# Will this change to a Trainium2 kernel pass its check?

The kernel runs 3 model parts in a row (gemma, jetmoe, whisper) on the 8 cores of one Trainium2 chip. It is written with Tile and Bass and kept as a source tree under src/, which a build step joins into one file. The check builds it, runs it in the instruction-level simulator with the race detector on, and compares the outputs with a reference. The source before the change passes.

## The change

~~~diff
--- a/src/common/plan.py
+++ b/src/common/plan.py
@@ -51,7 +51,7 @@
 DOWN_BANKS = ((0, 3), (3, 3), (6, 3), (9, 3), (12, 2), (14, 2))
 CUT_BANKS = ({"vector": 0, "scalar": 1}, {"vector": 2, "scalar": 3}, {"vector": 4}, {"scalar": 5})
 TURN_BANKS = ((6, 7), (6, 7), (0, 1), (4, 5))
-SUM_BANKS = ({"vector": 2, "scalar": 3}, {"vector": 6, "scalar": 7}, {"vector": 6}, {"scalar": 7})
+SUM_BANKS = ({"vector": 2, "scalar": 3}, {"vector": 6, "scalar": 7}, {"vector": 0}, {"scalar": 1})
 WHISPER_BANKS = {
     "b_qkv": 2, "columns": 5,
     "x_own": 3, "hT": (7, 5), "qk": 6, "v": 7, "qk_turned": 5, "qkc_turned": 7,
--- a/src/jetmoe/order.py
+++ b/src/jetmoe/order.py
@@ -7,7 +7,7 @@
 from src.common.plan import JETMOE
 from src.common.program import Layer
 from src.jetmoe.combine import collect, copy_sums, finish_sums, hand_on, send_rows, start_sums, store
-from src.jetmoe.config import BATCHES, BLOCKS_BEFORE, D, E, ND, OWN, TB
+from src.jetmoe.config import BATCHES, BLOCKS_BEFORE, D, E, N_GROUPS, ND, OWN, TB
 from src.jetmoe.dispatch import (
     evacuate_gathered, gather_tile, norm_scales, slot_scales, slot_scales_prepare, sum_squares, transpose_half,
 )
@@ -108,14 +108,16 @@
     k.rows_sent = k.ex.last_send
     yield
     k.ex.announce(shared)
+    for g in range(N_GROUPS):
+        start_sums(k, g)
     for i, groups in enumerate(BATCHES):
-        for g in groups:
-            start_sums(k, g)
         k.ex.announce(rows[i])
         for g in groups:
             finish_sums(k, g)
             copy_sums(k, g)
         hand_on(k, i)
+    k.handed_on = k.ex.last_send
+    yield
     k.ex.settle()
 def fallback(k):
     flag = k.nc.values_load(k.flag[:], min_val=0, max_val=N_CORES * E + E)
--- a/src/schedule.py
+++ b/src/schedule.py
@@ -48,6 +48,8 @@
     run(head, 1)
     run(tail, 1)
     head.send(j.rows_sent)
+    run(tail, 1)
+    head.send(j.handed_on)
     run(tail)
     run(head)
     jetmoe.fallback(j)
--- a/src/whisper/cross_kv.py
+++ b/src/whisper/cross_kv.py
@@ -4,7 +4,7 @@
 from src.common.plan import KV_BANKS
 from src.whisper.config import HF, NF, NK
 from src.whisper.vectors import vector_units
-ON_ACT = (1, 2)
+ON_ACT = (0,)
 def conflicts(pending, name):
     return pending[0] == "T" and name[0] != "T" and pending[1] == name[1]
 def kv_units(k):
--- a/src/whisper/loads.py
+++ b/src/whisper/loads.py
@@ -1,21 +1,21 @@
 from src.common.base import P
 from src.common.stream import in_steps, row, runs, tiles_of, whole
 from src.whisper.config import CW, D, IN_FLIGHT, LAST, LATE_IN_FLIGHT, NC, NF, NK, NM, UP
-def vectors(k):
-    k.space.lay(k, "first", rowsA=[2, D], b_qkv=[1, 3, CW], b_ck=[1, 320])
+def vectors(k, own):
+    k.space.lay(k, "first", rowsA=[2, D], b_qkv=[1, 3, CW], w_qkv=(3, own), b_ck=[1, 320])
     k.space.lay(k, "first", rowsB=[4, D], rowsO=[3, CW], b_cv=[1, 320], b_cq=[1, CW], b_up=[1, UP])
     def rows(tile, names):
         return [tile], [(tile[n : n + 1], row(k.ins[s][:])) for n, s in enumerate(names.split())]
     qkv = [k.b_qkv], [(k.b_qkv[:, n], row(k.ins["b_" + s][:])) for n, s in enumerate("qkv")]
-    first = [rows(k.rowsA, "g_a b_a"), qkv, rows(k.b_ck, "b_ck")]
     rest = [rows(k.rowsB, "g_c b_c g_m b_m"), rows(k.rowsO, "b_o b_co b_down")]
-    return first, [*rest, rows(k.b_cv, "b_cv"), rows(k.b_cq, "b_cq"), rows(k.b_up, "b_up")]
+    rest += [rows(k.b_cv, "b_cv"), rows(k.b_cq, "b_cq"), rows(k.b_up, "b_up")]
+    return [rows(k.rowsA, "g_a b_a"), qkv], rows(k.b_ck, "b_ck"), rest
 def load_early(k):
     ins = k.ins
     heads, own = (2, [P, 5, 320]), [P, NK, CW]
-    first, rest = vectors(k)
+    first, bias_k, rest = vectors(k, own)
     k.mem = [k.tile("first", "mem0", [P, D])]
-    k.space.lay(k, "first", w_ck=heads, w_qkv=(3, own))
+    k.space.lay(k, "first", w_ck=heads)
     k.mem += [k.tile("first", f"mem{f}", [P, D]) for f in range(1, NF)]
     k.space.lay(k, "first", w_cv=heads, w_cq=own)
     k.space.lay(k, "first", w_oO=[P, NC, CW], w_oC=[P, 2, CW])
@@ -26,14 +26,17 @@
         return k.mem[f], memr[:, f]
     def halves(tiles, src):
         return [(t, src[:, 5 * n : 5 * n + 5]) for n, t in enumerate(tiles)]
-    w_q, w_k, w_v = [(w, runs(ins["w_" + s], NK)) for w, s in zip(k.w_qkv, "qkv")]
+    w_qkv = [(w, runs(ins["w_" + s], NK)) for w, s in zip(k.w_qkv, "qkv")]
     mid = ins["w_o"][:, :].rearrange("(i r) c -> i r c", r=320)[:, 128:192].rearrange("i (s q) c -> i s (q c)", q=2)
     w_o = [([k.w_oO], [(k.w_oO[:, 0::2], wo[0:128]), (k.w_oO[:, 1::2], wo[192:320])])]
     w_o += [([k.w_oC], [(k.w_oC[:].rearrange("p q c -> p (q c)"), mid)])]
     w_cq = (k.w_cq, runs(ins["w_cq"], NK))
-    k.stream.load("whisper_k", [*first, *(whole(*load) for load in (mem(0), *halves(k.w_ck, wck)))])
-    k.frame_loads = [*(whole(*load) for load in (mem(1), mem(2), w_q, w_k, w_v)), *w_o, *rest]
+    k.stream.load("whisper_qkv", [*first, *(whole(*load) for load in w_qkv)])
+    k.k_loads = [bias_k, *(whole(*load) for load in (mem(0), *halves(k.w_ck, wck)))]
+    k.frame_loads = [*(whole(*load) for load in (mem(1), mem(2))), *w_o, *rest]
     k.next_loads = [whole(*load) for load in (mem(3), mem(4), mem(5), w_cq, *halves(k.w_cv, wcv))]
+def load_k(k, after):
+    k.stream.load("whisper_k", k.k_loads, after=after)
 def load_frames(k, after):
     k.stream.load("whisper_frames", k.frame_loads, after=after)
 def load_next(k):
--- a/src/whisper/order.py
+++ b/src/whisper/order.py
@@ -14,7 +14,7 @@
 from src.whisper.cross_query import (
     cross_q, cross_q_products, cross_q_tiles, cross_qc_tile, fold_cq, spread_cq, swap_cq,
 )
-from src.whisper.loads import load_early, load_frames, load_last, load_late, load_next
+from src.whisper.loads import load_early, load_frames, load_k, load_last, load_late, load_next
 from src.whisper.mlp import exchange_partials, final_residual, fold_up, gather_output, mlp, reduce_columns
 from src.whisper.plan import core_registers, remote_tiles
 from src.whisper.project import co_projection, o_projection, residual, residual_columns
@@ -36,24 +36,24 @@
     k.remote = remote_tiles(k)
     load_early(k)
     rows_sent = yield
-    load_frames(k, rows_sent)
+    load_k(k, rows_sent)
     k.nc.scalar.preload_act_table_set("natural_log_exp_and_others")
     make_zeros(k, "first")
-    keep_warm(k, 9, 7)
     core_registers(k)
     constants(k)
     k.background = Background(k, kv_units(k), conflicts)
     k.lnA, out = feature_columns(k, k.rowsA, "early", "lnA", "columns", F32)
     out()
     qkv_bias(k)
+    keep_warm(k, 5, 7)
     k.ex = Exchange(k.net, [tile[:] for tile in k.remote], sends=20, lanes=1, tally=True)
+    handed_on = yield
+    load_frames(k, handed_on)
     k.ex.everyone(k.hello[:], k.second[:], repeat="R p q -> S (R p) q")
-    k.background.run("T00 T01 k_bias K00a K01a K00b K01b")
+    k.background.run("T00 T01 k_bias")
     k.background.settle()
     yield
     k.ex.settle()
-    k.background.run("T10 T11 T20 K10 K11")
-    k.background.settle()
 def connect(k, handed):
     (x,) = handed.columns(D)
     k.x = x[0:T, :]
@@ -64,7 +64,7 @@
     ln1_normalize(k)
     load_late(k, after=k.mark["x"])
     ln1_transpose(k)
-    warm(4, 4)
+    run("K00 K01")
     out = residual_columns(k)
     project_qkv(k, 0)
     project_qkv(k, 1)
@@ -75,11 +75,11 @@
     drip(k)
     project_qkv(k, 2)
     self_transposes(k)
-    run("M0 T21")
+    run("T10 T11 T20")
     self_scores(k, 0)
     self_scores(k, 1)
     evacuate_v(k)
-    run("T30 K20 K21 T31")
+    run("K10 K11 M0 T21")
     warm(1, 0)
     self_softmax(k, 0)
     self_softmax(k, 1)
@@ -88,12 +88,12 @@
     self_mix(k, (0, 1))
     gather_mixO(k)
     drip(k)
-    run("T40")
+    run("T30 K20 K21")
     self_transposes_c(k)
-    run("K30")
+    run("T31 T40")
     self_scores(k, 2)
     self_softmax(k, 2)
-    run("K31")
+    run("K30")
     self_mix_transpose(k, (2,))
     warm(1, 4)
     self_mix(k, (2,))
@@ -103,7 +103,7 @@
     run = k.background.run
     row_tables(k)
     late_constants(k)
-    run("own")
+    run("own K31")
     k.background.settle()
     k.res1 = residual(k, k.xb, 4, 0, "res1")
     o_projection(k, lambda: run("T41 M2"), lambda: run("norms"))
--- a/src/whisper/vectors.py
+++ b/src/whisper/vectors.py
@@ -63,7 +63,7 @@
             nc.tensor.matmul(ps[:, n : n + 1], lhsT=k.b_ck[:, 192 * n : 192 * n + 128], rhs=one, start=True, stop=True)
         for lo in (0, 64):
             nc.tensor.matmul(ps[lo : lo + 64, 2:3], lhsT=k.b_ck[:, 128:192], rhs=one, start=True, stop=True)
-        return lambda: copy(nc, "vector", k.b_ckf[:], ps[:])
+        return lambda: copy(nc, "scalar", k.b_ckf[:], ps[:])
     def norms():
         k.lnB, out = feature_columns(k, k.rowsB, "work", "lnB", bank())
         return out
~~~

## Review

The diff changes ON_ACT from (1, 2) to (0,) in src/whisper/cross_kv.py, and src/whisper/order.py reorders the units named K, T and M that this file appears to make. Which engine, bank and tile does each unit use, and what does the conflicts function compare?

~~~text
$ cat -n src/whisper/cross_kv.py | sed -n '1,75p'
1	from src.common.base import ALU, BF16, F32, P, ts
2	from src.common.evacuate import copy, shifted
3	from src.common.matmul import accumulate, turn
4	from src.common.plan import KV_BANKS
5	from src.whisper.config import HF, NF, NK
6	from src.whisper.vectors import vector_units
7	ON_ACT = (1, 2)
8	def conflicts(pending, name):
9	    return pending[0] == "T" and name[0] != "T" and pending[1] == name[1]
10	def kv_units(k):
11	    nc = k.nc
12	    k.space.lay(k, "memT", memT=[P, NK, HF])
13	    k.space.lay(k, "remote", kn=[P, 2 * HF], kco=[P, HF], vn=[P, NF, 320])
14	    k.space.lay(k, "remote", F32, b_ckf=[P, 3])
15	    k.kv_banks = list(KV_BANKS)
16	    def bank():
17	        k.kv_banks.append(k.kv_banks.pop(0))
18	        return k.kv_banks[-1]
19	    def frames(f):
20	        return slice(128 * f, 128 * f + 128)
21	    def transpose(f, half):
22	        def unit():
23	            pt = k.bank("memT", [P, 5, 128], BF16, turn=half)
24	            blocks = [k.mem[f][:, 5 * half + a :: NK] for a in range(5)]
25	            k.last = turn(nc, [pt[:, a, :] for a in range(5)], blocks, k.const.ident)
26	            dst = k.memT[:, 5 * half : 5 * half + 5, frames(f)]
27	            return lambda: copy(nc, "scalar" if half or f in ON_ACT else "vector", dst, pt[:])
28	        return unit
29	    def k_heads(f, n):
30	        cell = {}
31	        dst, bias = k.kn[:, HF * n + 128 * f : HF * n + 128 * f + 128], k.b_ckf[:, n : n + 1]
32	        cols = slice(192 * n, 192 * n + 128)
33	        def multiply(half):
34	            pairs = [(k.w_ck[half][:, a, cols], k.memT[:, 5 * half + a, frames(f)]) for a in range(5)]
35	            k.last = accumulate(nc, cell["ps"][:], pairs, start=half == 0, stop=half == 1)
36	        def first():
37	            cell["ps"] = k.bank(bank(), [P, 128])
38	            multiply(0)
39	        def second():
40	            multiply(1)
41	            return lambda: shifted(nc, "scalar" if n or f in ON_ACT else "vector", dst, cell["ps"][:], bias)
42	        def whole():
43	            first()
44	            return second()
45	        return first, second, whole
46	    def k_middle(f):
47	        def unit():
48	            ps = k.bank(bank(), [P, 128])
49	            for a in range(NK):
50	                for b in range(2):
51	                    nc.tensor.matmul(
52	                        ps[ts(b, 64), :], lhsT=k.w_ck[a // 5][:, a % 5, 128:192], rhs=k.memT[:, a, frames(f + b)],
53	                        start=a == 0, stop=a == NK - 1,
54	                    )
55	            def out():
56	                for b in range(2):
57	                    shifted(nc, "scalar", k.kco[0:64, frames(f + b)], ps[ts(b, 64), :], k.b_ckf[ts(b, 64), 2:3])
58	            return out
59	        return unit
60	    def v_frames(f):
61	        cell = {}
62	        def multiply(half):
63	            pairs = [(k.memT[:, 5 * half + a, frames(f)], k.w_cv[half][:, a, :]) for a in range(5)]
64	            k.last = accumulate(nc, cell["ps"][:], pairs, start=half == 0, stop=half == 1)
65	        def first():
66	            cell["ps"] = k.bank(bank(), [P, 320])
67	            multiply(0)
68	        def second():
69	            ps = cell["ps"]
70	            multiply(1)
71	            return lambda: nc.vector.tensor_tensor(out=k.vn[:, f, :], in0=ps[:], in1=k.b_cvb[:], op=ALU.add)
72	        return [first, second]
73	    k_bias, norms, own, v_bias = vector_units(k, bank)
74	    units = dict(k_bias=k_bias, norms=norms, own=own, v_bias=v_bias)
75	    for f in range(NF):
~~~

The units shown return their PSUM copy as a closure, except the first halves in k_heads and v_frames, which return nothing: transposes use the named bank memT with turn=half (line 23), products take rotating banks from KV_BANKS (lines 15 to 18), and ON_ACT picks scalar or vector at lines 27 and 41; conflicts only pairs T with non-T of the same frame. Following KV_BANKS and SUM_BANKS from the diff into src/common/plan.py: which banks do these and memT occupy, and where do the tiles lie?

~~~text
$ cat -n src/common/plan.py | sed -n '1,80p'
1	from src.common.arena import check_apart
2	CONST = (210688, 2304)
3	GEMMA = {
4	    "h2": (0, 18432),
5	    "hid0": (18432, 18432),
6	    "hid1": (36864, 18432),
7	    "hid2": (55296, 18432),
8	    "hid3": (73728, 18432),
9	    "wo": (92160, 9216),
10	    "wr": (101376, 9216),
11	    "w0": (110592, 24576),
12	    "w1": (135168, 24576),
13	    "w2": (159744, 24576),
14	    "keep": (184320, 26368),
15	}
16	GEMMA_Y = (162176, 18432)
17	JETMOE = {
18	    "ring": (0, 90112),
19	    "hs_all": (90112, 11264),
20	    "mine2": (105472, 1024),
21	    "mine0": (159744, 1536),
22	    "xT": (110592, 16384),
23	    "recv": (126976, 8192),
24	    "rows": (135168, 8064),
25	    "ws": (143232, 11264),
26	    "early": (154496, 5248),
27	    "x": (162176, 18432),
28	    "late": (180608, 3712),
29	    "keep": (184320, 23808),
30	    "next": (208128, 2560),
31	}
32	DENSE = {"w": (110592, 24576), "hid": (143232, 11264), "x": (188416, 19712)}
33	WHISPER = {
34	    "remote": (0, 32768),
35	    "first": (32768, 57344),
36	    "memT": (90112, 15360),
37	    "late": (106496, 28672),
38	    "early": (135168, 8064),
39	    "wide": (143232, 15744),
40	    "work": (180608, 27520),
41	    "x": (208128, 2560),
42	}
43	GEMMA_BANKS = {
44	    "xT": (0, 1, 6), "rot": 7, "k": 2, "v": 3, "q": (4, 5),
45	    "scores": 6, "turned": 1, "mix": 7,
46	    "gain": (2, 3), "y": (2, 3), "row_y": 1, "row_x": 1, "sum_y": 0, "sum_x": 6, "x1T": 0, "r2": 6,
47	    "w_gate": (4, 2), "w_up": (5, 3),
48	    "w_gate_piped": (0, 2, 4), "w_up_piped": (1, 3, 5),
49	    "y2": (6, 5), "row_z": (0, 0, 0, 1), "sum_z": (7, 2, 7, 0),
50	}
51	DOWN_BANKS = ((0, 3), (3, 3), (6, 3), (9, 3), (12, 2), (14, 2))
52	CUT_BANKS = ({"vector": 0, "scalar": 1}, {"vector": 2, "scalar": 3}, {"vector": 4}, {"scalar": 5})
53	TURN_BANKS = ((6, 7), (6, 7), (0, 1), (4, 5))
54	SUM_BANKS = ({"vector": 2, "scalar": 3}, {"vector": 6, "scalar": 7}, {"vector": 6}, {"scalar": 7})
55	WHISPER_BANKS = {
56	    "b_qkv": 2, "columns": 5,
57	    "x_own": 3, "hT": (7, 5), "qk": 6, "v": 7, "qk_turned": 5, "qkc_turned": 7,
58	    "self_scores": (6, 5, 7), "self_P": 6, "self_mix": 5,
59	    "project": (5, 6), "gram": 7,
60	    "memT": (0, 1),
61	    "cq_rows": 0, "cq_gb": 5, "cq": 7, "cq_turned": 7, "cqc": 5,
62	    "scores": (0, 3), "P": (0, 1, 3, 4), "norm": 0, "mix": 2, "mix_c": 5,
63	    "up_gb": 4, "x2_turned": 7, "up": (0, 1, 2, 3, 4), "ln3": 6, "down": (7, 5, 0), "reduce": 4,
64	}
65	KV_BANKS = [2, 3, 4]
66	KV_BANKS_BESIDE_SCORES = [6, 7]
67	check_apart([JETMOE[r] for r in ("ws", "early", "late")], [GEMMA[r] for r in ("hid0", "h2", "wo")])
68	check_apart([WHISPER[r] for r in ("first", "memT", "early")], [JETMOE[r] for r in ("recv", "ws", "keep")])
69	check_apart([JETMOE[r] for r in ("mine0", "mine2")], [*DENSE.values(), *(WHISPER[r] for r in WHISPER)])
70	check_apart([WHISPER[r] for r in ("remote", "first", "memT", "early")], DENSE.values())
71	check_apart([JETMOE["x"], JETMOE["next"]], [*DENSE.values(), *(WHISPER[r] for r in WHISPER if r != "x")])
72	assert GEMMA_Y == JETMOE["x"] and JETMOE["next"] == WHISPER["x"]
~~~

Whisper region early and JetMoE region rows share bytes 135168 to 143232 (lines 24 and 38), remote and first lie in JetMoE's ring (lines 18, 34, 35), and memT uses banks 0 and 1, which SUM_BANKS entries 2 and 3 would now also take. From the diff's hunk in src/jetmoe/order.py: in what order do JetMoE's tail and its yields run?

~~~text
$ cat -n src/jetmoe/order.py | sed -n '60,139p'
60	    transpose_half(k, b, 1, "scalar")
61	    gather_tile(k, b)
62	def last_tiles(k):
63	    sum_squares(k, 0)
64	    gather_tile(k, 2)
65	    transpose_half(k, 2, 0, "vector")
66	    transpose_half(k, 2, 1, "scalar")
67	    sum_squares(k, 1)
68	    norm_scales(k, 0)
69	    gather_tile(k, 3)
70	    for b in (2, 3):
71	        sum_squares(k, b)
72	    for h in range(2):
73	        transpose_half(k, 3, h, "vector")
74	    norm_scales(k, 1)
75	def connect(k):
76	    remote = [k.hs_all[:], k.sx[0:OWN, :], k.x_next[:], *(tile[:] for tile in k.y_recv)]
77	    k.ex = Exchange(k.net, remote, sends=3 + len(BATCHES) + 2, lanes=len(BATCHES) + 1)
78	def before_routed(k):
79	    shared_products(k, 0)
80	    hs = [shared_activate(k, 0)]
81	    shared_products(k, 1)
82	    slot_scales_prepare(k)
83	    slot_scales(k)
84	    hs.append(shared_activate(k, 1))
85	    evacuate_gathered(k, (ND - 1,))
86	    shared_products(k, 2)
87	    shared_turn(k, 0, hs[0])
88	    evacuate_gathered(k, range(0, 4))
89	    shared_turn(k, 1, hs[1])
90	    hs.append(shared_activate(k, 2))
91	    evacuate_gathered(k, range(4, BLOCKS_BEFORE))
92	    shared_products(k, 3)
93	    shared_turn(k, 2, hs[2])
94	def routed(k):
95	    p = k.pipe
96	    keep_own_rows(k)
97	    gate_section(k, p)
98	    sent = shared_gather_send(k)
99	    load_window_starts(k)
100	    up_start_section(k, p)
101	    for arrival in sent:
102	        k.ex.announce(arrival)
103	    up_section(k, p)
104	    down_section(k, p)
105	def combine(k):
106	    shared = shared_rows_exchange(k)
107	    rows = [send_rows(k, i) for i in range(len(BATCHES))]
108	    k.rows_sent = k.ex.last_send
109	    yield
110	    k.ex.announce(shared)
111	    for i, groups in enumerate(BATCHES):
112	        for g in groups:
113	            start_sums(k, g)
114	        k.ex.announce(rows[i])
115	        for g in groups:
116	            finish_sums(k, g)
117	            copy_sums(k, g)
118	        hand_on(k, i)
119	    k.ex.settle()
120	def fallback(k):
121	    flag = k.nc.values_load(k.flag[:], min_val=0, max_val=N_CORES * E + E)
122	    with k.tc.If(flag > 0):
123	        recompute_dense(k)
124	def open_root(k):
125	    k.ex_root = Exchange(k.net, [k.y[:]], sends=len(BATCHES) * TB, lanes=len(BATCHES), stream="root")
126	def collections(k):
127	    return [lambda i=i, b=b: collect(k, i, b) for b in range(TB) for i in range(len(BATCHES))]
128	def collected(k):
129	    k.ex_root.root_arrived([k.y[:]])
130	    look_back(k.nc, [k.y])
131	    return [lambda _, b=b: store(k, b) for b in range(TB)]
132	def handed(k):
133	    return Handed([k.x_next[:]])
~~~

From the diff's hunk in src/whisper/order.py: where does each Whisper unit run?

~~~text
$ cat -n src/whisper/order.py | sed -n '24,100p'
24	)
25	from src.whisper.vectors import constants, feature_columns, late_constants, more_constants, qkv_bias, row_tables
26	class Whisper(Layer):
27	    def __init__(self, program):
28	        super().__init__(program, "whisper", Space(program.arena, "whisper", WHISPER, WHISPER_BANKS))
29	        self.mark = {}
30	        self.oT = None
31	        self.drips = []
32	def drip(k, n=1):
33	    for _ in range(min(n, len(k.drips))):
34	        k.drips.pop(0)()
35	def prepare(k):
36	    k.remote = remote_tiles(k)
37	    load_early(k)
38	    rows_sent = yield
39	    load_frames(k, rows_sent)
40	    k.nc.scalar.preload_act_table_set("natural_log_exp_and_others")
41	    make_zeros(k, "first")
42	    keep_warm(k, 9, 7)
43	    core_registers(k)
44	    constants(k)
45	    k.background = Background(k, kv_units(k), conflicts)
46	    k.lnA, out = feature_columns(k, k.rowsA, "early", "lnA", "columns", F32)
47	    out()
48	    qkv_bias(k)
49	    k.ex = Exchange(k.net, [tile[:] for tile in k.remote], sends=20, lanes=1, tally=True)
50	    k.ex.everyone(k.hello[:], k.second[:], repeat="R p q -> S (R p) q")
51	    k.background.run("T00 T01 k_bias K00a K01a K00b K01b")
52	    k.background.settle()
53	    yield
54	    k.ex.settle()
55	    k.background.run("T10 T11 T20 K10 K11")
56	    k.background.settle()
57	def connect(k, handed):
58	    (x,) = handed.columns(D)
59	    k.x = x[0:T, :]
60	    k.nc.scalar.preload_act_table_set("natural_log_exp_and_others")
61	    load_next(k)
62	def self_attention(k):
63	    run, warm = k.background.run, partial(keep_warm, k)
64	    ln1_normalize(k)
65	    load_late(k, after=k.mark["x"])
66	    ln1_transpose(k)
67	    warm(4, 4)
68	    out = residual_columns(k)
69	    project_qkv(k, 0)
70	    project_qkv(k, 1)
71	    out()
72	    more_constants(k)
73	    evacuate_qk(k)
74	    swap_c(k)
75	    drip(k)
76	    project_qkv(k, 2)
77	    self_transposes(k)
78	    run("M0 T21")
79	    self_scores(k, 0)
80	    self_scores(k, 1)
81	    evacuate_v(k)
82	    run("T30 K20 K21 T31")
83	    warm(1, 0)
84	    self_softmax(k, 0)
85	    self_softmax(k, 1)
86	    self_mix_transpose(k, (0, 1))
87	    warm(1, 0)
88	    self_mix(k, (0, 1))
89	    gather_mixO(k)
90	    drip(k)
91	    run("T40")
92	    self_transposes_c(k)
93	    run("K30")
94	    self_scores(k, 2)
95	    self_softmax(k, 2)
96	    run("K31")
97	    self_mix_transpose(k, (2,))
98	    warm(1, 4)
99	    self_mix(k, (2,))
100	    gather_mixC(k)
~~~

The orders show that K00 and K01 now run just before residual_columns (new line 67), without a settle, and that the K and T units after them in self_attention run without a settle too. Hence the open hazard: copies still pending while another tile takes the bank. From the Background name at line 45: which file defines it, and where do the names x_own, columns, memT, start_sums and everyone occur?

~~~text
$ grep -rnE 'class Background|"x_own"|"columns"|SUM_BANKS|def (start_sums|finish_sums|copy_sums|hand_on|send_rows|everyone|announce|settle|keep_warm|residual_columns|bank|turn|accumulate|load)\(|last_send|core_barrier|"memT"|KV_BANKS|kv_banks' src
src/jetmoe/order.py:108:    k.rows_sent = k.ex.last_send
src/jetmoe/combine.py:5:from src.common.plan import SUM_BANKS
src/jetmoe/combine.py:7:def send_rows(k, i):
src/jetmoe/combine.py:11:    width, (_, at) = GROUPS[g][1] * P // len(SUM_BANKS[g]), in_batch(g)
src/jetmoe/combine.py:12:    for n, (name, b) in enumerate(SUM_BANKS[g].items()):
src/jetmoe/combine.py:14:def start_sums(k, g):
src/jetmoe/combine.py:20:def finish_sums(k, g):
src/jetmoe/combine.py:25:def copy_sums(k, g):
src/jetmoe/combine.py:28:def hand_on(k, i):
src/whisper/cross_kv.py:4:from src.common.plan import KV_BANKS
src/whisper/cross_kv.py:12:    k.space.lay(k, "memT", memT=[P, NK, HF])
src/whisper/cross_kv.py:15:    k.kv_banks = list(KV_BANKS)
src/whisper/cross_kv.py:16:    def bank():
src/whisper/cross_kv.py:17:        k.kv_banks.append(k.kv_banks.pop(0))
src/whisper/cross_kv.py:18:        return k.kv_banks[-1]
src/whisper/cross_kv.py:23:            pt = k.bank("memT", [P, 5, 128], BF16, turn=half)
src/whisper/order.py:6:from src.common.plan import KV_BANKS_BESIDE_SCORES, WHISPER, WHISPER_BANKS
src/whisper/order.py:46:    k.lnA, out = feature_columns(k, k.rowsA, "early", "lnA", "columns", F32)
src/whisper/order.py:131:    k.kv_banks[:] = KV_BANKS_BESIDE_SCORES
src/whisper/project.py:7:def residual_columns(k):
src/whisper/project.py:8:    pt = k.bank("x_own", [80, 2, T], BF16)
src/whisper/project.py:56:    k.mark[name + "s"] = k.ex.last_send
src/common/arena.py:19:    def bank(self, name, shape, dtype, bank):
src/common/arena.py:50:    def bank(self, role, shape, dtype=F32, turn=0):
src/common/stream.py:62:    def load(self, name, loads, after=None, flight=SLOTS, **how):
src/common/plan.py:36:    "memT": (90112, 15360),
src/common/plan.py:54:SUM_BANKS = ({"vector": 2, "scalar": 3}, {"vector": 6, "scalar": 7}, {"vector": 6}, {"scalar": 7})
src/common/plan.py:56:    "b_qkv": 2, "columns": 5,
src/common/plan.py:57:    "x_own": 3, "hT": (7, 5), "qk": 6, "v": 7, "qk_turned": 5, "qkc_turned": 7,
src/common/plan.py:60:    "memT": (0, 1),
src/common/plan.py:65:KV_BANKS = [2, 3, 4]
src/common/plan.py:66:KV_BANKS_BESIDE_SCORES = [6, 7]
src/common/plan.py:68:check_apart([WHISPER[r] for r in ("first", "memT", "early")], [JETMOE[r] for r in ("recv", "ws", "keep")])
src/common/plan.py:70:check_apart([WHISPER[r] for r in ("remote", "first", "memT", "early")], DENSE.values())
src/common/steps.py:17:class Background:
src/common/steps.py:29:    def settle(self):
src/common/matmul.py:3:def accumulate(nc, out, pairs, start=True, stop=True, raises=None, **how):
src/common/matmul.py:20:def turn(nc, outs, blocks, ident, raises=None):
src/common/matmul.py:41:def keep_warm(k, n, bank):
src/common/exchange.py:41:    def last_send(self):
(44 lines in all)
~~~

The grep placed Background in src/common/steps.py line 17, x_own in bank 3 through residual_columns at src/whisper/project.py lines 7 and 8, and start_sums at src/jetmoe/combine.py line 14. The lines printed of its 44 do not show where everyone is defined. From Background at steps.py line 17: how many copies stay pending after a run, and does conflicts flush T10 before a K unit that reads it?

~~~text
$ cat -n src/common/steps.py | sed -n '1,50p'
1	def run(steps, count=None):
2	    while count is None or count > 0:
3	        try:
4	            next(steps)
5	        except StopIteration:
6	            return
7	        if count is not None:
8	            count -= 1
9	def play(*steps):
10	    for step in steps:
11	        if callable(step):
12	            step()
13	        elif isinstance(step, tuple):
14	            run(*step)
15	        else:
16	            run(step)
17	class Background:
18	    def __init__(self, k, units, conflicts):
19	        self.k, self.units, self.conflicts = k, units, conflicts
20	        self.copy_out, self.pending, self.loads = None, "", []
21	    def run(self, names, load=1):
22	        for name in names.split():
23	            assert not (self.pending and self.conflicts(self.pending, name)), (self.pending, name)
24	            copy_out = self.units.pop(name)()
25	            self.settle()
26	            self.copy_out, self.pending = copy_out, name
27	            for _ in range(min(load, len(self.loads))):
28	                self.loads.pop(0)(self.k.last)
29	    def settle(self):
30	        if self.copy_out:
31	            self.copy_out()
32	        self.copy_out, self.pending = None, ""
33	    def load_rest(self, instruction):
34	        while self.loads:
35	            self.loads.pop(0)(instruction)
~~~

Background keeps one copy pending and emits it after the next unit's matmuls (lines 24 to 26); no T pair in the new order meets the assertion at line 23. Running K30 last before warm(1, 4) leaves its copy pending, so bank 4 is a hazard. From keep_warm, listed at src/common/matmul.py line 41: does it take a bank tile, and what does it write there?

~~~text
$ cat -n src/common/matmul.py | sed -n '1,50p'
1	from src.common.base import BF16, P
2	from src.common.evacuate import copy
3	def accumulate(nc, out, pairs, start=True, stop=True, raises=None, **how):
4	    pairs = list(pairs)
5	    for n, (lhsT, rhs) in enumerate(pairs):
6	        last = nc.tensor.matmul(out, lhsT, rhs, start=start and n == 0, stop=stop and n == len(pairs) - 1, **how)
7	        if raises is not None:
8	            raises[0].signal(last, *(raises[1] if n == len(pairs) - 1 else ()))
9	    return last
10	def accumulate_in_parts(nc, out, pairs, cuts):
11	    pairs, last = list(pairs), None
12	    for n, (lhsT, rhs) in enumerate(pairs):
13	        if n in cuts:
14	            yield last
15	        last = nc.tensor.matmul(out, lhsT, rhs, start=n == 0, stop=n == len(pairs) - 1)
16	def multiply_used(nc, out, lhsT, rhs, register, whole, **how):
17	    if not whole:
18	        out, rhs = out.shape_from_register(register), rhs.shape_from_register(register)
19	    return nc.tensor.matmul(out, lhsT, rhs, skip_group_check=True, **how)
20	def turn(nc, outs, blocks, ident, raises=None):
21	    for n, (out, block) in enumerate(zip(outs, blocks)):
22	        rows = block.shape[0]
23	        last = nc.tensor.transpose(out, block, ident[0:rows, 0:rows])
24	        if raises is not None:
25	            raises[0].signal(last, *(raises[1] if n == len(outs) - 1 else ()))
26	    return last
27	def multiply_out(k, engine, out, role, pairs, turns=0):
28	    ps = k.bank(role, list(out.shape), turn=turns)
29	    last = accumulate(k.nc, ps[:], pairs)
30	    copy(k.nc, engine, out, ps[:])
31	    return last
32	def turn_out(k, engine, out, role, blocks, turns=0):
33	    ps = k.bank(role, list(out.shape), BF16, turn=turns)
34	    turn(k.nc, [ps[:, n, :] for n in range(len(blocks))], blocks, k.const.ident)
35	    copy(k.nc, engine, out, ps[:])
36	def spread_row(nc, out, row, const):
37	    return nc.tensor.matmul(out, const.ones[0:1, 0 : out.shape[0]], row, start=True, stop=True)
38	def make_zeros(k, region, columns=512):
39	    k.zeros = k.tile(region, "zeros", [P, columns])
40	    k.nc.vector.memset(k.zeros[:], 0.0)
41	def keep_warm(k, n, bank):
42	    columns = k.zeros.shape[1]
43	    ps = k.bank(bank, [P, columns])
44	    for _ in range(n):
45	        k.nc.tensor.matmul(ps[:], k.zeros[:, 0:P], k.zeros[:], start=True, stop=True)
~~~

keep_warm takes a bank tile of its own and writes zeros with start=True (lines 43 to 45), so a K30 result still pending in its bank would meet a new tile there. From k.bank, listed at src/common/arena.py lines 19 and 50: does taking a bank release the earlier tile at that moment?

~~~text
$ cat -n src/common/arena.py | sed -n '1,75p'
1	from src.common.base import BF16, BYTES, F32, product
2	SBUF_BYTES = 212992
3	N_BANKS = 8
4	BANK_BYTES = 2048
5	def rounded(n, to=32):
6	    return (n + to - 1) // to * to
7	def overlap(a, b):
8	    return a[0] < b[0] + b[1] and b[0] < a[0] + a[1]
9	def check_apart(one, other):
10	    shared = [(a, b) for a in one for b in other if overlap(a, b)]
11	    assert not shared, shared
12	class Arena:
13	    def __init__(self, sbuf, psum):
14	        self.sbuf, self.psum, self.count = sbuf, psum, 0
15	    def place(self, name, shape, dtype, at):
16	        size = product(shape[1:]) * BYTES[dtype]
17	        assert 0 <= at and at + size <= SBUF_BYTES and at % 32 == 0, (name, at, size)
18	        return self.sbuf.tile(list(shape), dtype, name=name, offset=at)
19	    def bank(self, name, shape, dtype, bank):
20	        size = product(shape[1:]) * BYTES[dtype]
21	        assert bank * BANK_BYTES + size <= N_BANKS * BANK_BYTES, (name, bank, size)
22	        self.count += 1
23	        return self.psum.tile(list(shape), dtype, name=f"{name}_{self.count}", offset=bank * BANK_BYTES)
24	class Space:
25	    def __init__(self, arena, layer, regions, banks):
26	        self.arena, self.layer, self.regions, self.banks = arena, layer, regions, banks
27	        ranges = sorted(regions.values())
28	        for n, one in enumerate(ranges):
29	            check_apart([one], ranges[n + 1 :])
30	        assert sum(ranges[-1]) <= SBUF_BYTES, (layer, ranges[-1])
31	        self.used = dict.fromkeys(regions, 0)
32	    def tile(self, region, name, shape, dtype=BF16, at=None):
33	        first, size = self.regions[region]
34	        need = rounded(product(shape[1:]) * BYTES[dtype])
35	        if at is None:
36	            at = self.used[region]
37	            self.used[region] += need
38	        assert at + need <= size, (self.layer, region, name, at, need, size)
39	        return self.arena.place(f"{self.layer}_{name}", shape, dtype, first + at)
40	    def lay(self, owner, region, dtype=BF16, **shapes):
41	        for name, shape in shapes.items():
42	            if isinstance(shape, tuple):
43	                tiles = [self.tile(region, f"{name}{i}", shape[1], dtype) for i in range(shape[0])]
44	            else:
45	                tiles = self.tile(region, name, shape, dtype)
46	            setattr(owner, name, tiles)
47	    def free(self, *regions):
48	        for region in regions:
49	            self.used[region] = 0
50	    def bank(self, role, shape, dtype=F32, turn=0):
51	        banks = role if isinstance(role, int) else self.banks[role]
52	        if not isinstance(banks, int):
53	            banks = banks[turn % len(banks)]
54	        return self.arena.bank(f"{self.layer}_{role}", shape, dtype, banks)
~~~

Each bank call places a new PSUM tile at a fixed offset with no explicit release (lines 19 to 23), so these lines leave the order of overlapping tiles to Tile. The bank of K30 depends on how many units rotate KV_BANKS before it. From the names bank, units and run read in cross_kv.py and order.py: which units call bank() and in what order do they run, and how are K names mapped?

~~~text
$ grep -rnE 'bank\(\)|, bank\)|units\[|units\.|units \||run\("|warm\(|k_heads|v_frames\(|k_middle|\.pop\(|drips|def (k_bias|norms|own|v_bias)' src/whisper
src/whisper/cross_kv.py:16:    def bank():
src/whisper/cross_kv.py:17:        k.kv_banks.append(k.kv_banks.pop(0))
src/whisper/cross_kv.py:29:    def k_heads(f, n):
src/whisper/cross_kv.py:37:            cell["ps"] = k.bank(bank(), [P, 128])
src/whisper/cross_kv.py:46:    def k_middle(f):
src/whisper/cross_kv.py:48:            ps = k.bank(bank(), [P, 128])
src/whisper/cross_kv.py:60:    def v_frames(f):
src/whisper/cross_kv.py:66:            cell["ps"] = k.bank(bank(), [P, 320])
src/whisper/cross_kv.py:73:    k_bias, norms, own, v_bias = vector_units(k, bank)
src/whisper/cross_kv.py:76:        v = v_frames(f)
src/whisper/cross_kv.py:78:            units[f"T{f}{n}"] = transpose(f, n)
src/whisper/cross_kv.py:79:            for part, unit in zip(("a", "b", ""), k_heads(f, n)):
src/whisper/cross_kv.py:80:                units[f"K{f}{n}{part}"] = unit
src/whisper/cross_kv.py:81:            units[f"V{f}{n}"] = v[n]
src/whisper/cross_kv.py:83:            units[f"M{f}"] = k_middle(f)
src/whisper/order.py:31:        self.drips = []
src/whisper/order.py:33:    for _ in range(min(n, len(k.drips))):
src/whisper/order.py:34:        k.drips.pop(0)()
src/whisper/order.py:42:    keep_warm(k, 9, 7)
src/whisper/order.py:51:    k.background.run("T00 T01 k_bias K00a K01a K00b K01b")
src/whisper/order.py:55:    k.background.run("T10 T11 T20 K10 K11")
src/whisper/order.py:67:    warm(4, 4)
src/whisper/order.py:78:    run("M0 T21")
src/whisper/order.py:82:    run("T30 K20 K21 T31")
src/whisper/order.py:83:    warm(1, 0)
src/whisper/order.py:87:    warm(1, 0)
src/whisper/order.py:91:    run("T40")
src/whisper/order.py:93:    run("K30")
src/whisper/order.py:96:    run("K31")
src/whisper/order.py:98:    warm(1, 4)
src/whisper/order.py:106:    run("own")
src/whisper/order.py:109:    o_projection(k, lambda: run("T41 M2"), lambda: run("norms"))
src/whisper/order.py:111:    run("K40 T50 T51 K41 K50 K51 M4 v_bias")
src/whisper/order.py:114:    k.background.run("V%d0 V%d1" % (f, f))
src/whisper/order.py:126:    run("V00 V01 V10 V11")
src/whisper/order.py:152:    keep_warm(k, 1, 6)
src/whisper/order.py:156:    keep_warm(k, 1, 6)
src/whisper/order.py:162:    warm(6, 6)
src/whisper/order.py:164:    co_projection(k, lambda: warm(2, 3))
src/whisper/order.py:166:    assert not k.drips
(52 lines in all)
~~~

Counting from bank 2: if k_bias rotates once, the new order gives K00 3, K01 4, K10 2, K11 3, M0 4, K20 2, K21 3, K30 4, with K30 pending at warm(1, 4); if it does not, K30 has 3. The shown lines name k_bias but not its body, which the diff likely puts in src/whisper/vectors.py near line 63. Does it call bank() once, and do qkv_bias and own?

~~~text
$ cat -n src/whisper/vectors.py | sed -n '24,100p'
24	            out=k.every16[:], in_=k.const.ident[:].rearrange("p (r s) -> p s r", s=16), axis=AX.X, op=ALU.add
25	        )
26	def late_constants(k):
27	    for t in (k.kco, k.kcr):
28	        k.nc.gpsimd.memset(t[64:128, :], 0.0)
29	    k.mark["cleared"] = k.nc.gpsimd.memset(k.OUT[:], 0.0)
30	def row_tables(k):
31	    pool = k.nc.gpsimd
32	    k.space.lay(k, "first", sel=[120, 2, 128], tok=[120, 2, T], tokC=[120, TC])
33	    pool.memset(k.sel[:], 1.0)
34	    pool.memset(k.tok[:], 0.0)
35	    pool.memset(k.tokC[:], 0.0)
36	    for j, n in enumerate((NA, NB)):
37	        select(pool, k.sel[:, j, 0:64], ALU.is_ge, 0.0, n - 1, -1, 0)
38	        select(pool, k.sel[:, j, 64:128], ALU.is_ge, 0.0, -n, 1, 0)
39	        cols = k.tok[:, j, 0:NA] if j == 0 else k.tok[:, j, NA:T]
40	        diagonal(pool, cols)
41	        diagonal(pool, cols, n)
42	    diagonal(pool, k.tokC[:], 2 * NB)
43	def qkv_bias(k):
44	    ps = k.bank("b_qkv", [T, 3, CW])
45	    spread_row(k.nc, ps[:], k.b_qkv[:], k.const)
46	    k.b_qkvb = k.tile("early", "b_qkv_bc", [T, 3, CW])
47	    copy(k.nc, "scalar", k.b_qkvb[:], ps[:])
48	def feature_columns(k, rows, region, name, bank, dtype=BF16):
49	    nc, n = k.nc, rows.shape[0]
50	    ps = k.bank(bank, [P, NK, n])
51	    for a in range(NK):
52	        nc.tensor.matmul(ps[:, a, :], lhsT=rows[:, a::NK], rhs=k.const.ident[:n, :n], start=True, stop=True)
53	    cols = k.tile(region, name, [P, NK, n], dtype)
54	    return cols, lambda: copy(nc, "vector", cols[:], ps[:])
55	def own_columns(k, m):
56	    return bass.ds(k.col0 + m, CW // 2, 2)
57	def vector_units(k, bank):
58	    nc = k.nc
59	    def k_bias():
60	        ps = k.bank(bank(), [P, 3])
61	        one = k.const.ones[0:1, 0:1]
62	        for n in range(2):
63	            nc.tensor.matmul(ps[:, n : n + 1], lhsT=k.b_ck[:, 192 * n : 192 * n + 128], rhs=one, start=True, stop=True)
64	        for lo in (0, 64):
65	            nc.tensor.matmul(ps[lo : lo + 64, 2:3], lhsT=k.b_ck[:, 128:192], rhs=one, start=True, stop=True)
66	        return lambda: copy(nc, "vector", k.b_ckf[:], ps[:])
67	    def norms():
68	        k.lnB, out = feature_columns(k, k.rowsB, "work", "lnB", bank())
69	        return out
70	    def own():
71	        ps = k.bank(bank(), [80, 2, 7])
72	        for m in range(2):
73	            nc.tensor.matmul(
74	                ps[:, m, 0:4], lhsT=k.rowsB[:, own_columns(k, m)], rhs=k.const.ident[:4, :4], start=True, stop=True
75	            )
76	            nc.tensor.matmul(ps[:, m, 4:7], lhsT=k.rowsO[:, m::2], rhs=k.const.ident[:3, :3], start=True, stop=True)
77	        k.own = k.tile("work", "own", [80, 2, 7], F32)
78	        return lambda: copy(nc, "vector", k.own[:], ps[:])
79	    def v_bias():
80	        ps = k.bank(bank(), [P, 320])
81	        spread_row(nc, ps[:], k.b_cv[:], k.const)
82	        k.b_cvb = k.tile("work", "b_cv_bc", [P, 320])
83	        return lambda: copy(nc, "scalar", k.b_cvb[:], ps[:])
84	    return k_bias, norms, own, v_bias
~~~

k_bias takes one bank (line 60) and qkv_bias takes fixed bank 2, so the new order gives K30 bank 4, and keep_warm(1, 4) takes bank 4 while the K30 copy is still unemitted. From sbuf.tile and psum.tile with an offset in arena.py: in the library, what does a tile placed over an older one wait for, and what happens to a later read of the older one?

~~~text
$ grep -rnE '(overlap|releas|deadlock).*(tile|slot|offset|cycle|pool|read|access)|(tile|slot|pool).*(overlap|deadlock|releas(e|ed) )' docs
(library or docs, not printed)
~~~

The grep pointed to docs/trainium-docs/programming-models/02-tile.md, lines 48 and 246: hand-placed tiles may overlap, Tile still adds waits for the earlier tiles' users before a first write, and a release depends on all accessors of a tile. Line 48 was cut off. From those lines: what happens when the older tile, here K30's, is read after the newer tile was written in program order?

~~~text
$ cat -n docs/trainium-docs/programming-models/02-tile.md | sed -n '44,60p'
(library or docs, not printed)
~~~

By line 48, Tile holds a tile's first write back until older tiles sharing its bytes have been used for the last time. So warm(1, 4) on the tensor engine waits for the K30 copy, emitted only after it. Does the check stop on that cycle? Open: the exchange and stream code, combine.py, the waits between SUM_BANKS and memT, and the engine of the self_mix(2) copy were not read.

## Verdict

1. The change moves K, T and M units later in src/whisper/order.py, and changes SUM_BANKS, the yields, the loads and ON_ACT.
2. Background.run (steps.py:24-26) emits a unit's copy after the next unit's matmuls. No new order meets the assertion at line 23.
3. Up to K30, bank() rotates 2, 3, 4. New order: k_bias 2, K00 3, K01 4, K10 2, K11 3, M0 4, K20 2, K21 3, K30 4. T units use banks 0 and 1.
4. Before, K30 also had bank 4, but K31 ran before warm(1, 4), so the K30 copy was already emitted and K31 pended in bank 2.
5. Now run("K30") is last before self_mix_transpose and warm(1, 4). keep_warm (matmul.py:43-45) places a new tile in bank 4 and writes it while the K30 copy is unemitted; run("own K31") emits that copy later.
6. For a tile placed with offset=, Tile holds the first write back until older tiles sharing its bytes have been used for the last time. The warm matmul therefore waits for K30's copy on vector (cross_kv.py:41). That copy likely stands behind vector work of self_mix(2) or later, which needs matmuls behind the warm one. This is a cycle, and weighs most.
7. x_own in bank 3 is clear: K00's copy is emitted after K01's matmuls.
8. Open: SUM_BANKS against memT, the reordered exchange, loads with after=, and region first against the ring; combine.py and the exchange and stream code were not read.

Forecast: deadlock.

## The check

~~~text
tile_stack_gemma_jetmoe_whisper.py: 50 modules, 3112 lines
E   concourse.bass_interp.DeadlockException: Deadlock detected!
E   Tile whisper_4_178_8938 (needed by I-8939, InstMatmult from src/common/matmul.py:45) is waiting for a slot of tag 'offset=8192 bytes=2048 bufs=1 align_bytes=32' of pool 'psum' (bufs=1); all of that tag's slots are held by whisper_4_176_8922.
E   If the tiles on a line above must be live at the same time, raise bufs= for their tag or give some of them another tag.
E   If tiles on the same bytes must be live at the same time, give one of them other bytes, for example with offset= or a larger ring window.
Core 0 deadlocked waiting for tile slot whisper_4_178_8938 (space=PSUM, bytes=262144, tag=Some("offset=8192 bytes=2048 bufs=1 align_bytes=32_psum_98")) in I-8939
(cores stuck: [0]; every core's waits and its program are in check.log)
1 failed
~~~

## Finding the cause

The check stopped at the build with a slot cycle at offset 8192: a matmul of keep_warm (src/common/matmul.py line 45) waits for whisper_4_178_8938 while whisper_4_176_8922 holds the slot. Offset 8192 is 4 times the 2048 bytes of BANK_BYTES, bank 4. From those two names: which lines wrote and will read whisper_4_176_8922, and where is each engine stopped in check.log?

~~~text
$ grep -rnE 'whisper_4_17[68]|waiting|cross_kv.py|order.py:(9|10)[0-9]' check.log
2:Core 0, ins I-8942, InstMatmult from src/common/matmul.py:6 deadlocked waiting for instruction I-8939, InstMatmult from src/common/matmul.py:45 to start in instruction I-8942
3:Core 0, ins I-8943, InstTensorCopy from src/common/evacuate.py:4 deadlocked waiting for instruction I-8942, InstMatmult from src/common/matmul.py:6 to complete in instruction I-8943
4:Core 0, ins I-8944, InstRemoteDMABroadcastHostgenTriggerAnt from src/common/exchange.py:46 deadlocked waiting for instruction I-8943, InstTensorCopy from src/common/evacuate.py:4 to complete in instruction I-8944
5:Core 0, ins I-8945, InstRemoteWaitInc from src/common/exchange.py:58 deadlocked waiting for instruction I-8944, InstRemoteDMABroadcastHostgenTriggerAnt from src/common/exchange.py:46 to complete in instruction I-8945
6:Core 0, ins I-8946, BassTileSwitchBlock from src/common/peers.py:16 deadlocked waiting for instruction I-8945, InstRemoteWaitInc from src/common/exchange.py:58 to start in instruction I-8946
7:Core 0, ins I-9075, BassTileSwitchBlock from src/common/peers.py:16 deadlocked waiting for instruction I-9002, InstRemoteDMAHostgenTriggerAnt from src/common/exchange.py:84 to start in instruction I-9075
8:Core 0, ins I-9075, BassTileSwitchBlock from src/common/peers.py:16 deadlocked waiting for instruction I-9065, InstRemoteDMAHostgenTriggerAnt from src/common/exchange.py:84 to start in instruction I-9075
9:Core 0, ins I-9075, BassTileSwitchBlock from src/common/peers.py:16 deadlocked waiting for instruction I-8977, InstRemoteDMAHostgenTriggerAnt from src/common/exchange.py:84 to start in instruction I-9075
10:Core 0, ins I-9075, BassTileSwitchBlock from src/common/peers.py:16 deadlocked waiting for instruction I-9040, InstRemoteDMAHostgenTriggerAnt from src/common/exchange.py:84 to start in instruction I-9075
11:Core 0, ins I-9075, BassTileSwitchBlock from src/common/peers.py:16 deadlocked waiting for instruction I-8952, InstRemoteDMAHostgenTriggerAnt from src/common/exchange.py:84 to start in instruction I-9075
12:Core 0, ins I-9075, BassTileSwitchBlock from src/common/peers.py:16 deadlocked waiting for instruction I-9015, InstRemoteDMAHostgenTriggerAnt from src/common/exchange.py:84 to start in instruction I-9075
13:Core 0, ins I-9075, BassTileSwitchBlock from src/common/peers.py:16 deadlocked waiting for instruction I-8990, InstRemoteDMAHostgenTriggerAnt from src/common/exchange.py:84 to start in instruction I-9075
14:Core 0, ins I-9075, BassTileSwitchBlock from src/common/peers.py:16 deadlocked waiting for instruction I-9053, InstRemoteDMAHostgenTriggerAnt from src/common/exchange.py:84 to start in instruction I-9075
15:Core 0, ins I-9075, BassTileSwitchBlock from src/common/peers.py:16 deadlocked waiting for instruction I-8965, InstRemoteDMAHostgenTriggerAnt from src/common/exchange.py:84 to start in instruction I-9075
[cut]
~~~

Lines 2 to 6 show a matmul of matmul.py line 6, I-8942, behind the warm matmul I-8939; its copy I-8943, then the exchange and a block switch follow. The lines did not show the users of whisper_4_176_8922. From that name: which instructions of check.log write and read it?

~~~text
$ grep -rnE 'whisper_[0-9a-zA-Z_]+_17[0-9]_[0-9]+|whisper_(4|2|3)_18[0-4]_[0-9]+' check.log
17458:Core 0 deadlocked waiting for tile slot whisper_4_178_8938 (space=PSUM, bytes=262144, tag=Some("offset=8192 bytes=2048 bufs=1 align_bytes=32_psum_98")) in instruction I-8939
31098:E   Tile whisper_4_178_8938 (needed by I-8939, InstMatmult from src/common/matmul.py:45) is waiting for a slot of tag 'offset=8192 bytes=2048 bufs=1 align_bytes=32' of pool 'psum' (bufs=1); all of that tag's slots are held by whisper_4_176_8922.
~~~

Those lines show I-8939 blocked on the slot, but not the instructions that use whisper_4_176_8922. From lines 20590 to 20636 of the log: which vector instruction that reads whisper_4_176_8922 is still to run?

~~~text
$ cat -n check.log | sed -n '20590,20636p'
20590	I-55: DVE EventSemaphore wait:S[barrier_Pool_Activation_PE_DVE_SP_release]>=1  update:S[barrier_Pool_Activation_PE_DVE_SP_release]--1
20591	I-56:  SP Drain wait:S[barrier_Pool_Activation_PE_DVE_SP_release]==0  update:S[barrier_Pool_Activation_PE_DVE_SP_gather]++1
20592	I-57:  SP EventSemaphore wait:S[barrier_Pool_Activation_PE_DVE_SP_release]>=1  update:S[barrier_Pool_Activation_PE_DVE_SP_release]--1
20593	I-58:  PL Drain 
20594	I-59:  PL EventSemaphore wait:S[barrier_Pool_Activation_PE_DVE_SP_gather]>=4  update:S[barrier_Pool_Activation_PE_DVE_SP_gather]-=4
20595	I-60:  PL EventSemaphore  update:S[barrier_Pool_Activation_PE_DVE_SP_release]+=4
20596	I-61:  PL ReplicaGroupHandshakeAnt replica_groups=[[0, 1, 2, 3, 4, 5, 6, 7]]  update:S[all_core_barrier_sem_49]++1
20597	I-62:  PL EventSemaphore wait:S[all_core_barrier_sem_49]>=1 
20598	I-63: ACT Drain wait:S[barrier_Pool_Activation_PE_DVE_SP_release]==0  update:S[barrier_Pool_Activation_PE_DVE_SP_gather]++1
20599	I-64: ACT EventSemaphore wait:S[barrier_Pool_Activation_PE_DVE_SP_release]>=1  update:S[barrier_Pool_Activation_PE_DVE_SP_release]--1
20600	I-65:  PE Drain wait:S[barrier_Pool_Activation_PE_DVE_SP_release]==0  update:S[barrier_Pool_Activation_PE_DVE_SP_gather]++1
20601	I-66:  PE EventSemaphore wait:S[barrier_Pool_Activation_PE_DVE_SP_release]>=1  update:S[barrier_Pool_Activation_PE_DVE_SP_release]--1
20602	I-67: DVE Drain wait:S[barrier_Pool_Activation_PE_DVE_SP_release]==0  update:S[barrier_Pool_Activation_PE_DVE_SP_gather]++1
20603	I-68: DVE EventSemaphore wait:S[barrier_Pool_Activation_PE_DVE_SP_release]>=1  update:S[barrier_Pool_Activation_PE_DVE_SP_release]--1
20604	I-69:  SP Drain wait:S[barrier_Pool_Activation_PE_DVE_SP_release]==0  update:S[barrier_Pool_Activation_PE_DVE_SP_gather]++1
20605	I-70:  SP EventSemaphore wait:S[barrier_Pool_Activation_PE_DVE_SP_release]>=1  update:S[barrier_Pool_Activation_PE_DVE_SP_release]--1
20606	I-71:  PL Drain 
20607	I-72:  PL EventSemaphore wait:S[barrier_Pool_Activation_PE_DVE_SP_gather]>=4  update:S[barrier_Pool_Activation_PE_DVE_SP_gather]-=4
20608	I-73:  PL EventSemaphore  update:S[barrier_Pool_Activation_PE_DVE_SP_release]+=4
20609	I-74:  PL Drain is_reset_sema=True reset_range_start=100 reset_range_stop=101 
20610	I-75:  PL EVENT_SEMAPHORE_RANGE_CLEAR isa_opcode=176 mode=1 range_first=100 range_last=100 
20611	I-76: ACT Drain wait:S[barrier_Pool_Activation_PE_DVE_SP_release]==0  update:S[barrier_Pool_Activation_PE_DVE_SP_gather]++1
20612	I-77: ACT EventSemaphore wait:S[barrier_Pool_Activation_PE_DVE_SP_release]>=1  update:S[barrier_Pool_Activation_PE_DVE_SP_release]--1
20613	I-78:  PE Drain wait:S[barrier_Pool_Activation_PE_DVE_SP_release]==0  update:S[barrier_Pool_Activation_PE_DVE_SP_gather]++1
20614	I-79:  PE EventSemaphore wait:S[barrier_Pool_Activation_PE_DVE_SP_release]>=1  update:S[barrier_Pool_Activation_PE_DVE_SP_release]--1
[cut]
~~~

The printed lines show neither I-8939 nor the reader of whisper_4_176_8922. From the tile name: does the log show any instruction that reads it?

~~~text
$ grep -rnE '4_176|I-892[2-9]: |I-893[0-9]: |I-894[0-6]: ' check.log
31098:E   Tile whisper_4_178_8938 (needed by I-8939, InstMatmult from src/common/matmul.py:45) is waiting for a slot of tag 'offset=8192 bytes=2048 bufs=1 align_bytes=32' of pool 'psum' (bufs=1); all of that tag's slots are held by whisper_4_176_8922.
~~~

The log shows I-8939, the warm matmul, blocked on the bank 4 slot; the lines did not print the reader of whisper_4_176_8922. From the rotation counted above, bank 3's K21 copy is emitted during run("T31 T40"), before warm. Does warm(1, 3) let the build and the run finish?

The message names whisper_4_178_8938, the keep_warm tile at offset 8192, which is bank 4, waiting for whisper_4_176_8922 in the same slot. By the rotation of KV_BANKS (k_bias 2, K00 3, K01 4, K10 2, K11 3, M0 4, K20 2, K21 3) that holder is K30, likely, since its copy is not printed. Background.run emits a copy only after the next unit's matmuls. The change moved K31 from before warm(1, 4) in src/whisper/order.py to run("own K31"), so the K30 copy is emitted after the warm matmul that needs its bank. The self_mix matmul I-8942 starts only after the warm one, its copy I-8943 and the exchange follow, and the block switch I-8946 waits for them. The K30 copy is emitted after these and likely stands behind them; the printed lines do not show it.

~~~diff
--- a/src/whisper/order.py
+++ b/src/whisper/order.py
@@ -95,7 +95,7 @@
     self_softmax(k, 2)
     run("K30")
     self_mix_transpose(k, (2,))
-    warm(1, 4)
+    warm(1, 3)
     self_mix(k, (2,))
     gather_mixC(k)
     drip(k, 2)
~~~

The build should no longer meet the slot cycle: bank 3 last held K21, whose copy is emitted when T31 runs, and the next rotation uses are own in bank 2 and K31 in bank 3. The check likely passes; the exchange order and the loads were not read and remain the uncertain part.

~~~text
tile_stack_gemma_jetmoe_whisper.py: 50 modules, 3112 lines
Relative error of output 0 in the simulator: 7.891e-03
Relative error of output 1 in the simulator: 8.938e-03
Relative error of output 2 in the simulator: 1.003e-02
1 passed
~~~

## Why

The change to src/whisper/order.py moves K31 from before warm(1, 4) to run("own K31"). Background.run emits a unit's copy after the next unit's matmuls, so K30's copy was still unemitted at warm(1, 4). The KV_BANKS count puts K30 in bank 4, where this warm call writes. At the build, its tile whisper_4_178_8938 waited for the slot held by whisper_4_176_8922. No printed log line shows that holder's reader or what kept it back; naming it K30 rests on the count. Changing only warm(1, 4) to warm(1, 3) passed, which bears out the bank collision.

In these runs, the warm call after self_mix_transpose(k, (2,)) held when its bank differed from that of the pending K copy (4 against 2 before the change, 3 against 4 after the fix), and failed when both were 4.

Read before the verdict: src/whisper/cross_kv.py:1-75, src/common/plan.py:1-80, src/jetmoe/order.py:60-139, src/whisper/order.py:24-100, src/common/steps.py:1-50, src/common/matmul.py:1-50, src/common/arena.py:1-75, src/whisper/vectors.py:24-100, docs/trainium-docs/programming-models/02-tile.md:44-60.
